# Will this change to a Trainium2 kernel pass its check?

The kernel runs 3 model parts in a row (bertl, mixerl, mpt1b) on the 8 cores of one Trainium2 chip. It is written with Tile and Bass and kept as a source tree under src/, which a build step joins into one file. The check builds it, runs it in the instruction-level simulator with the race detector on, and compares the outputs with a reference. The source before the change passes.

## The change

~~~diff
--- a/src/bertl/ffn.py
+++ b/src/bertl/ffn.py
@@ -23,7 +23,7 @@
             for b in ("hid", "part", "rcv"):
                 k.keep(f"{b}_first", k.buf(f"{b}_first"))
         for h in range(HIDDEN_TILES):
-            yield up_part(k, n, h, k["hid_first"], at, 1 if n < 2 and h else 0)
+            yield up_part(k, n, h, k["hid_first"], at, (1, 1, 0)[n])
         end = at + WIDTHS[n] // OWN
         for t in range(at, end):
             yield down(k, "first", t, "vs")
--- a/src/bertl/norm_m.py
+++ b/src/bertl/norm_m.py
@@ -6,8 +6,6 @@
     n2, y0 = k.buf(f"n2_{which}"), k.keep(f"y0_{which}", k.buf(f"y0_{which}"))
     v = total.value()
     mean, rstd = norm.stats(k, v, rows, EPS)
-    if which == "first":
-        k.stream.push(4, k.last_stats)
     norm.affine(k, y0, v, mean, rstd, k["row_gm"][:rows, :], k["row_bm"][:rows, :], n2[:rows, :])
     return Step(v=4.2)
 def first(k):
--- a/src/bertl/plan.py
+++ b/src/bertl/plan.py
@@ -47,7 +47,7 @@
     "n2_rest": Buf((64, 1024), "chan", "mffn", F32),
     "y0_first": Buf((96, 1024), "norm", "end"),
     "y0_rest": Buf((64, 1024), "chan", "end"),
-    "y0_all_first": Buf((128, 6, 1024), "p.up", "end"),
+    "y0_all_first": Buf((128, 6, 1024), "mffn", "end"),
     "y0_all_rest": Buf((128, 4, 1024), "p.up", "end"),
     "row_gm": Buf((128, 1024), "load", "mffn"),
     "row_bm": Buf((128, 1024), "load", "mffn"),
--- a/src/bertl/softmax.py
+++ b/src/bertl/softmax.py
@@ -21,7 +21,8 @@
     nc, qA, kA, ps = k.nc, k[f"qA{seg}"], k[f"kA{seg}"], k.banks.pair()
     for c in range(2):
         nc.tensor.matmul(ps[:, c, :HALF], lhsT=kA[:, h, r * 128 : (r + 1) * 128], rhs=qA[:, h, c * HALF : (c + 1) * HALF], start=True, stop=True)
-    nc.scalar.activation(out=pT[:, r, :].rearrange("p (c t) -> p c t", c=2), in_=ps[:, :, :HALF], func=ACT.Exp)
+    exp = nc.scalar.activation(out=pT[:, r, :].rearrange("p (c t) -> p c t", c=2), in_=ps[:, :, :HALF], func=ACT.Exp)
+    k.stream.push(1 if seg == 1 and (h or r > 1) else 0, exp)
     return Step(pe=0.35, s=0.7, slack=0.9)
 def weigh(k, seg, a, z, pT, mix):
     nc, vA, n = k.nc, k[f"vA{seg}"], z - a
--- a/src/common/norm.py
+++ b/src/common/norm.py
@@ -7,7 +7,7 @@
     nc, n = k.nc, v.shape[1] // CHUNK
     st, mv = k.turn("bn_stats"), k.turn("bn_mv")
     for c in range(n):
-        k.last_stats = nc.vector.bn_stats(out=st[:rows, c, :], in_=v[:, c * CHUNK : (c + 1) * CHUNK])
+        nc.vector.bn_stats(out=st[:rows, c, :], in_=v[:, c * CHUNK : (c + 1) * CHUNK])
     nc.vector.bn_aggr(out=mv[:rows, 0:2], in_=st[:rows, :n, :])
     nc.vector.tensor_scalar(out=mv[:rows, 2:3], in0=mv[:rows, 1:2], scalar1=eps, scalar2=None, op0=ALU.add)
     nc.gpsimd.tensor_tensor(out=mv[:rows, 3:4], in0=mv[:rows, 2:3], in1=k.consts.minus_half[:rows, :], op=ALU.pow)
--- a/src/mixerl/channel_ffn.py
+++ b/src/mixerl/channel_ffn.py
@@ -14,7 +14,7 @@
     for h in range(HIDDEN_TILES):
         out = hid[:, h, :, :].rearrange("p i (r q) -> p r i q", q=16)
         rhs = lambda j: every[:, :, j, :]
-        yield up_unit(k, k["w_cup"], h, n * 128, rhs, K_STEPS, out, "p (r i q) -> p r i q", dict(r=8, q=16), k["b_fold"], 1 if which == "crit" else 0)
+        yield up_unit(k, k["w_cup"], h, n * 128, rhs, K_STEPS, out, "p (r i q) -> p r i q", dict(r=8, q=16), k["b_fold"])
     for t in range(n):
         yield down_unit(k, k["w_cdown"], lambda j: hid[:, j, t, :], HIDDEN_TILES, 0, part[:, t, :], "vs" if which == "crit" else "ss")
         if which == "crit" or t == n - 1:
--- a/src/mixerl/channel_norm.py
+++ b/src/mixerl/channel_norm.py
@@ -10,7 +10,6 @@
     nc, x2, n = k.nc, k.keep("x2", k.buf("x2")), k.buf("nc")
     nc.vector.tensor_tensor(out=x2, in0=k["y0_first"], in1=k["deltaR"].rearrange("p r c -> p (r c)"), op=ALU.add)
     norm.normalize(k, n, x2, *norm.stats(k, x2, ROWS, EPS))
-    k.stream.push(2, k.last_stats)
     yield Step(v=4.5)
     ps = flip(k, n, ROWS)
     for name, lo, hi, copy in (("crit", 0, CRIT, nc.vector.tensor_copy), ("rest", CRIT, ROWS, nc.vector.tensor_copy)):
--- a/src/mixerl/token_mix.py
+++ b/src/mixerl/token_mix.py
@@ -13,8 +13,7 @@
     for j in range(HIDDEN_TILES):
         chain(k, ps[:, j, :], [(w_tu[:, r, j * 128 : (j + 1) * 128], hx[:, r, :]) for r in range(CORES)])
     for j in range(HIDDEN_TILES):
-        gelu = nc.scalar.activation(out=uT[:, j, :], in_=ps[:, j, :], func=ACT.Gelu_apprx_tanh, bias=k["b_tu"][:, j : j + 1], scale=1.0)
-    k.stream.push(2, gelu)
+        nc.scalar.activation(out=uT[:, j, :], in_=ps[:, j, :], func=ACT.Gelu_apprx_tanh, bias=k["b_tu"][:, j : j + 1], scale=1.0)
     yield Step(pe=mm(32, 128), s=1.4)
     acc, delta = k.banks.pair(), k.buf("delta")
     for i in range(6):
--- a/src/mpt1b/config.py
+++ b/src/mpt1b/config.py
@@ -3,6 +3,6 @@
 EPS = 1e-5
 ROWS = 32
 HIDDEN_TILES = 8
-K_STEPS = 16
+K_STEPS = 8
 CHUNKS, WIDTH = 4, 512
 
--- /dev/null
+++ b/src/mpt1b/fold.py
@@ -0,0 +1,14 @@
+from concourse import mybir
+from src.common.weave import Done, Idle, Need, Step
+ALU = mybir.AluOpType
+def lane(k):
+    yield Need("x1_1")
+    g, each = k["g_p"], 4
+    for j in range(8):
+        w, v = k[f"w_pup{j // each}"][:, j % each, :], k[f"w_pup{2 + j // each}"][:, j % each, :]
+        yield Idle("v")
+        k.nc.vector.tensor_scalar(out=v, in0=v, scalar1=g[:, 8 + j : 9 + j], scalar2=None, op0=ALU.mult)
+        k.nc.vector.scalar_tensor_tensor(out=w, in0=w, scalar=g[:, j : j + 1], in1=v, op0=ALU.mult, op1=ALU.add)
+        yield Step(v=1.6, slack=1.6)
+    yield Done("w_pup")
+
--- a/src/mpt1b/loads.py
+++ b/src/mpt1b/loads.py
@@ -6,9 +6,9 @@
         for n in range(4):
             t = k.keep(f"{name}{n}", k.buf(f"{name}{n}"))
             k.stream.add([Load(t[:, a : a + each, :], view[:, 2 * n * each + a : 2 * n * each + a + each, :]) for a in (0, each)])
-class Quarters:
-    def __init__(self, k, name, steps):
-        self.parts, self.each = [k[f"{name}{n}"] for n in range(4)], steps // 4
+class Parts:
+    def __init__(self, k, name, n, steps):
+        self.parts, self.each = [k[f"{name}{x}"] for x in range(n)], steps // n
     def __getitem__(self, at):
         p, j, cols = at
         return self.parts[j // self.each][p, j % self.each, cols]
--- a/src/mpt1b/mlp.py
+++ b/src/mpt1b/mlp.py
@@ -5,11 +5,12 @@
 from src.common.outputs import send_out
 from src.common.weave import Done, Need, Step, mm
 from src.mpt1b.config import CHUNKS, HIDDEN_TILES, K_STEPS, ROWS, WIDTH
-from src.mpt1b.loads import Quarters
+from src.mpt1b.loads import Parts
 def lane(k):
     yield Need("n3")
+    yield Need("w_pup")
     every, hid = k["n3_all"], k.buf("hid3T")
-    w_up, w_down = Quarters(k, "w_pup", K_STEPS), Quarters(k, "w_pdown", HIDDEN_TILES)
+    w_up, w_down = Parts(k, "w_pup", 2, K_STEPS), Parts(k, "w_pdown", 4, HIDDEN_TILES)
     for h in range(HIDDEN_TILES):
         out = hid[:, h, :, :].rearrange("p i (r q) -> p r i q", q=16)
         yield up_unit(k, w_up, h, 256, lambda j: every[:, :, j, :], K_STEPS, out, "p (r i q) -> p r i q", dict(r=8, q=16))
--- a/src/mpt1b/norm.py
+++ b/src/mpt1b/norm.py
@@ -1,4 +1,3 @@
-from concourse import mybir
 from src.common import norm
 from src.common.exchange import to_all
 from src.common.flip import flip
@@ -10,12 +9,10 @@
     norm.normalize(k, n3, v, *norm.stats(k, v, ROWS, EPS))
     yield Step(v=3.2)
     ps = flip(k, n3, ROWS)
-    for g in range(2):
-        gain = k["g_p"][:, 8 * g : 8 * g + 8].unsqueeze(2).broadcast_to([128, 8, ROWS])
-        nc.vector.tensor_tensor(out=n3T[:, 8 * g : 8 * g + 8, :], in0=ps, in1=gain, op=mybir.AluOpType.mult)
-    yield Step(pe=0.4, v=0.8)
+    nc.vector.tensor_copy(out=n3T, in_=ps)
+    yield Step(pe=0.4, v=0.4)
     every = k.keep("n3_all", k.buf("n3_all"))
     to_all(k, every.rearrange("p r j t -> p r (j t)"), n3T.rearrange("p j t -> p (j t)"), stream="n3")
     yield Done("n3_sent")
-    yield Done("n3", 2.3, 5.7)
+    yield Done("n3", 2.3, 2.8)
 
--- a/src/mpt1b/plan.py
+++ b/src/mpt1b/plan.py
@@ -1,11 +1,11 @@
 from src.common.arena import Buf
 from src.mpt1b.config import CHUNKS, ROWS, WIDTH
 BUFFERS = {
-    **{f"w_pup{n}": Buf((128, 4, 1024), "ffn", "end") for n in range(4)},
+    **{f"w_pup{n}": Buf((128, 4, 1024), "att", "end" if n < 2 else "mffn") for n in range(4)},
     **{f"w_pdown{n}": Buf((128, 2, 2048), "ffn5", "end") for n in range(4)},
     "n3": Buf((ROWS, 1024), "mffn", "mffn"),
-    "n3T": Buf((128, 16, ROWS), "mffn", "p.up"),
-    "n3_all": Buf((128, 8, 16, ROWS), "chan", "p.down"),
+    "n3T": Buf((128, 8, ROWS), "mffn", "p.up"),
+    "n3_all": Buf((128, 8, 8, ROWS), "chan", "p.down"),
     "hid3T": Buf((128, 8, 2, 128), "p.up", "p.down"),
     "part3": Buf((128, CHUNKS, 2, WIDTH), "p.down", "end"),
     "rcv3": Buf((128, CHUNKS, 2, WIDTH), "mffn", "end"),
--- a/src/schedule.py
+++ b/src/schedule.py
@@ -4,7 +4,7 @@
 from src.common.warm import warm
 from src.common.weave import Done, Idle, Need, Weaver
 from src.mixerl import channel_ffn, channel_norm, fold, loads as mloads, token_mix, token_norm
-from src.mpt1b import loads as ploads, mlp, norm as pnorm
+from src.mpt1b import fold as pfold, loads as ploads, mlp, norm as pnorm
 ENGINES = {mybir.EngineType.PE, mybir.EngineType.Activation, mybir.EngineType.DVE, mybir.EngineType.SP}
 def spine(k):
     yield from norm_m.first(k)
@@ -15,20 +15,23 @@
     yield from channel_ffn.finish(k, "crit")
     yield from pnorm.lane(k)
 def side_work(k):
+    yield Need("v1")
+    ploads.queue(k)
     yield Need("x1_0")
-    ploads.queue(k)
     yield Idle("v")
     yield mloads.prepare(k)
     yield Idle("v")
     yield fold.fold(k)
 def outputs(k):
+    y0, y1 = k.outs[0], k.outs[1]
+    yield Need("m_crit_sent")
+    gather_out(k, k.buf("y0_all_first"), k["y0_first"], y0, ((2, 1, 2), (2, 0, 2), (2, 512, 1)))
+    yield Done("y0_out", 0, 8.5)
     yield Need("y0_rest")
     yield Need("n3_sent")
     yield Need("m_rest_sent")
-    y0, y1 = k.outs[0], k.outs[1]
-    gather_out(k, k.buf("y0_all_first"), k["y0_first"], y0, ((2, 1, 2), (2, 0, 2), (2, 512, 1)))
     gather_out(k, k.buf("y0_all_rest"), k["y0_rest"], y0, ((4, 768, 1),))
-    yield Done("y0_out", 0, 14.0)
+    yield Done("y0_out", 0, 5.7)
     yield Need("y1_rest")
     gather_out(k, k.buf("y1_all_crit"), k["y1_crit"], y1, ((2, 1, 2),))
     gather_out(k, k.buf("y1_all_rest"), k["y1_rest"][32:, :], y1, ((2, 0, 2), (2, 512, 1)))
@@ -42,7 +45,7 @@
         Weaver().run([
             spine(k), tail(k), norm_m.rest(k), channel_ffn.finish(k, "rest"), outputs(k), mlp.finish(k),
             softmax.lane(k), scores.lane(k), oproj.lane(k, 0), oproj.lane(k, 1), channel_ffn.lane(k, "crit"),
-            channel_norm.residual(k), side_work(k), bffn.lane_first(k), qkv.lane(k), bffn.lane_rest(k),
+            channel_norm.residual(k), side_work(k), pfold.lane(k), bffn.lane_first(k), qkv.lane(k), bffn.lane_rest(k),
             channel_ffn.lane(k, "rest"), mlp.lane(k),
         ])
 
~~~

## Review

The diff moves the start of y0_all_first in src/bertl/plan.py from p.up to mffn and gives w_pup0 to w_pup3 the start att in src/mpt1b/plan.py. This look, from the hunk in src/bertl/plan.py, asks which other buffers are listed there and over which phases each of them lives.

~~~text
$ cat -n src/bertl/plan.py | sed -n '1,70p'
1	from src.bertl.config import HEAD, HEADS, SEG, SEG_OWN, WIDTHS
2	from src.common.arena import F32, Buf
3	A, Z = "att", "oproj"
4	BUFFERS = {
5	    "x0": Buf((128, 5, 1024), "load", "proj"),
6	    "x1": Buf((128, 5, 1024), "load", "proj"),
7	    "xT": Buf((128, 8, 2 * SEG), "load", "proj"),
8	    "zeros": Buf((128, 512), "load", "proj"),
9	    "w_q": Buf((128, 8, 128), "load", "proj"),
10	    "w_k": Buf((128, 8, 128), "load", "proj"),
11	    "w_v": Buf((128, 8, 128), "load", "proj"),
12	    "rows_a": Buf((16, 128), "load", "proj"),
13	    "rows_b": Buf((96, 128), "load", "proj"),
14	    "cols_a": Buf((128, 16), "load", "end", F32),
15	    "cols_b": Buf((128, 96), "load", "end", F32),
16	    "b_q8": Buf((128, 1), "load", "proj", F32),
17	    "qT": Buf((128, SEG), "proj", Z, slots=2),
18	    "kT": Buf((128, SEG), "proj", Z, slots=2),
19	    "qA": Buf((128, HEADS, SEG), "proj", Z, slots=2),
20	    "kA": Buf((128, HEADS, SEG), "proj", Z, slots=2),
21	    "vA": Buf((128, 5, HEADS, HEAD + 1), "proj", Z, slots=2),
22	    "mx": Buf((128, 5, HEADS, 2), "proj", Z, F32, slots=2),
23	    "mx1": Buf((128, 5, HEADS), "proj", Z, F32, slots=2),
24	    "negm": Buf((128, 5, HEADS), "proj", Z, slots=2),
25	    "pT": Buf((128, 5, SEG), "proj", Z, slots=3),
26	    "rsum": Buf((128, 3, HEADS), "proj", Z, F32, slots=4),
27	    "mix": Buf((128, 5, HEADS, HEAD), "proj", "ffn", slots=2),
28	    "mixR": Buf((SEG_OWN, 8, 128), "load", "ffn", slots=2),
29	    "mixT": Buf((128, 8, SEG_OWN), A, "ffn", slots=2),
30	    "w_o": Buf((128, 8, 1024), "load", "ffn"),
31	    "x_own": Buf((SEG_OWN + 1, 1024), "load", "ffn", slots=2),
32	    "n1": Buf((SEG_OWN, 1024), A, "ffn", slots=2),
33	    "x1_tmp": Buf((128, 8, SEG_OWN), A, "ffn", F32),
34	    **{f"x1T{n}": Buf((128, 8, w), A, "mffn" if n == 3 else "norm") for n, w in enumerate(WIDTHS)},
35	    "x1c": Buf((128, 8, 96), A, "norm"),
36	    **{f"x1_all{n}": Buf((128, 8, 8, w), A, "chan" if n == 3 else "ffn") for n, w in enumerate(WIDTHS)},
37	    "w_up": Buf((128, 8, 512), "load", "chan"),
38	    "w_down": Buf((128, 4, 1024), "load", "chan"),
39	    "row_bd": Buf((1, 1024), "load", "mffn"),
40	    "hid_first": Buf((128, 4, 6, 128), "ffn", "ffn"),
41	    "part_first": Buf((128, 6, 1024), "ffn", "norm"),
42	    "rcv_first": Buf((128, 6, 1024), "att", "norm"),
43	    "hid_rest": Buf((128, 4, 4, 128), "norm", "chan"),
44	    "part_rest": Buf((128, 4, 1024), "norm", "chan"),
45	    "rcv_rest": Buf((128, 4, 1024), "ffn5", "mffn"),
46	    "n2_first": Buf((96, 1024), "norm", "norm", F32),
47	    "n2_rest": Buf((64, 1024), "chan", "mffn", F32),
48	    "y0_first": Buf((96, 1024), "norm", "end"),
49	    "y0_rest": Buf((64, 1024), "chan", "end"),
50	    "y0_all_first": Buf((128, 6, 1024), "p.up", "end"),
51	    "y0_all_rest": Buf((128, 4, 1024), "p.up", "end"),
52	    "row_gm": Buf((128, 1024), "load", "mffn"),
53	    "row_bm": Buf((128, 1024), "load", "mffn"),
54	}
~~~

Lines 5 to 53 of src/bertl/plan.py list the phases: rcv_rest runs from ffn5 to mffn, n2_rest from chan to mffn, part_rest from norm to chan. Two of them, rcv_rest and n2_rest, still live at mffn, where y0_all_first now starts; part_rest is listed up to chan. From the import of Buf at line 2, this look asks how src/common/arena.py places buffers and whether lifetimes guard remote writes.

~~~text
$ cat -n src/common/arena.py | sed -n '1,80p'
1	from dataclasses import dataclass
2	from concourse import mybir
3	BF16, F32 = mybir.dt.bfloat16, mybir.dt.float32
4	ALIGN = 32
5	LIMIT = 206 * 1024
6	@dataclass(frozen=True)
7	class Buf:
8	    shape: tuple
9	    first: str
10	    last: str
11	    dtype: object = BF16
12	    slots: int = 1
13	    @property
14	    def slot_bytes(self):
15	        n = 2 if self.dtype == BF16 else 4
16	        for d in self.shape[1:]:
17	            n *= d
18	        return -(-n // ALIGN) * ALIGN
19	def place(buffers, moments, limit=LIMIT):
20	    when = {m: i for i, m in enumerate(moments)}
21	    span = {n: (when[b.first], when[b.last]) for n, b in buffers.items()}
22	    size = {n: b.slot_bytes * b.slots for n, b in buffers.items()}
23	    placed = {}
24	    for n in sorted(buffers, key=lambda n: (-(span[n][1] - span[n][0]), -size[n], n)):
25	        a, z = span[n]
26	        assert a <= z, f"{n} ends before it begins"
27	        taken = sorted((o, o + size[m]) for m, o in placed.items() if span[m][0] <= z and a <= span[m][1])
28	        at = 0
29	        for lo, hi in taken:
30	            if at + size[n] <= lo:
31	                break
32	            at = max(at, hi)
33	        assert at + size[n] <= limit, f"no room for {n}: {size[n]} bytes at {at}"
34	        placed[n] = at
35	    return placed
36	class Arena:
37	    def __init__(self, k, buffers, moments):
38	        self.buffers, self.at = buffers, place(buffers, moments)
39	        self.pool = k.stack.enter_context(k.tc.sbuf_pool(name="arena", bufs=1))
40	        self.made = 0
41	    def tile(self, name, slot=0):
42	        b = self.buffers[name]
43	        assert 0 <= slot < b.slots, (name, slot)
44	        self.made += 1
45	        return self.pool.tile(list(b.shape), b.dtype, offset=self.at[name] + slot * b.slot_bytes, name=f"{name}_{self.made}")
~~~

The hunks of the diff name phases such as mffn, p.up and ffn5 whose order and placement are not yet printed. This look asks where the phase names and the mixer and MPT buffers, which may share bytes with y0_all_first or with w_pup0 to w_pup3, are listed across the plans of src/.

~~~text
$ grep -rnE '"ffn5"|PHASES|Arena\(|arena\.|y0_all|SBUF_BYTES|Buf\(\(.*(chan|mffn|p\.up)' src
src/mpt1b/plan.py:5:    **{f"w_pdown{n}": Buf((128, 2, 2048), "ffn5", "end") for n in range(4)},
src/mpt1b/plan.py:6:    "n3": Buf((ROWS, 1024), "mffn", "mffn"),
src/mpt1b/plan.py:7:    "n3T": Buf((128, 16, ROWS), "mffn", "p.up"),
src/mpt1b/plan.py:8:    "n3_all": Buf((128, 8, 16, ROWS), "chan", "p.down"),
src/mpt1b/plan.py:9:    "hid3T": Buf((128, 8, 2, 128), "p.up", "p.down"),
src/mpt1b/plan.py:11:    "rcv3": Buf((128, CHUNKS, 2, WIDTH), "mffn", "end"),
src/mpt1b/plan.py:13:    "y2_all": Buf((128, 2, WIDTH), "p.up", "end", slots=CHUNKS),
src/bertl/plan.py:34:    **{f"x1T{n}": Buf((128, 8, w), A, "mffn" if n == 3 else "norm") for n, w in enumerate(WIDTHS)},
src/bertl/plan.py:36:    **{f"x1_all{n}": Buf((128, 8, 8, w), A, "chan" if n == 3 else "ffn") for n, w in enumerate(WIDTHS)},
src/bertl/plan.py:37:    "w_up": Buf((128, 8, 512), "load", "chan"),
src/bertl/plan.py:38:    "w_down": Buf((128, 4, 1024), "load", "chan"),
src/bertl/plan.py:39:    "row_bd": Buf((1, 1024), "load", "mffn"),
src/bertl/plan.py:43:    "hid_rest": Buf((128, 4, 4, 128), "norm", "chan"),
src/bertl/plan.py:44:    "part_rest": Buf((128, 4, 1024), "norm", "chan"),
src/bertl/plan.py:45:    "rcv_rest": Buf((128, 4, 1024), "ffn5", "mffn"),
src/bertl/plan.py:47:    "n2_rest": Buf((64, 1024), "chan", "mffn", F32),
src/bertl/plan.py:49:    "y0_rest": Buf((64, 1024), "chan", "end"),
src/bertl/plan.py:50:    "y0_all_first": Buf((128, 6, 1024), "p.up", "end"),
src/bertl/plan.py:51:    "y0_all_rest": Buf((128, 4, 1024), "p.up", "end"),
src/bertl/plan.py:52:    "row_gm": Buf((128, 1024), "load", "mffn"),
src/bertl/plan.py:53:    "row_bm": Buf((128, 1024), "load", "mffn"),
src/schedule.py:29:    gather_out(k, k.buf("y0_all_first"), k["y0_first"], y0, ((2, 1, 2), (2, 0, 2), (2, 512, 1)))
src/schedule.py:30:    gather_out(k, k.buf("y0_all_rest"), k["y0_rest"], y0, ((4, 768, 1),))
src/common/program.py:13:        self.arena = Arena(self, BUFFERS, MOMENTS)
src/common/program.py:24:        return self.arena.tile(name, slot)
src/common/program.py:27:        return self.arena.tile(name, n % self.arena.buffers[name].slots)
src/plan.py:6:MOMENTS = ("load", "proj", "att", "oproj", "ffn", "ffn5", "norm", "tok", "chan", "mffn", "p.up", "p.down", "end")
src/mixerl/plan.py:16:    "hx": Buf((ROWS, 8, 128), "ffn5", T),
src/mixerl/plan.py:19:    "deltaR": Buf((ROWS, 8, 128), "ffn5", C),
src/mixerl/plan.py:31:    "hid2_rest": Buf((128, 4, 4, 128), Y, "p.up"),
src/mixerl/plan.py:36:    "y1_all_crit": Buf((128, 2, 1024), "p.up", "end"),
src/mixerl/plan.py:37:    "y1_all_rest": Buf((128, 4, 1024), "p.up", "end"),
~~~

src/common/arena.py lines 24 to 34 place each buffer by longest span, and src/plan.py line 6 orders the phases, so the two diff plan changes re-place many buffers. Against LIMIT at line 5, this look asks what spans and sizes the buffers of src/mixerl/plan.py add, a file which the grep named.

~~~text
$ cat -n src/mixerl/plan.py | sed -n '1,60p'
1	from src.common.arena import F32, Buf
2	from src.mixerl.config import CRIT, ROWS
3	T, C, Y = "tok", "chan", "mffn"
4	BUFFERS = {
5	    "w_tu": Buf((ROWS, 8, 512), "load", T),
6	    "w_td": Buf((128, 4, 768), "load", T),
7	    "td_raw": Buf((2, 384), "load", "ffn"),
8	    "b_td": Buf((128, 6), "load", T, F32),
9	    "row_gt": Buf((128, 1024), "load", T),
10	    "row_bt": Buf((128, 1024), "load", T),
11	    "row_bcd": Buf((128, 1024), "load", Y),
12	    "b_c16": Buf((128, 8), "load", T),
13	    "b_fold": Buf((128, 4), "load", Y, F32),
14	    "nt": Buf((ROWS, 1024), T, T, F32),
15	    "h_t": Buf((ROWS, 1024), T, C),
16	    "hx": Buf((ROWS, 8, 128), "ffn5", T),
17	    "uT": Buf((128, 4, 128), T, C),
18	    "delta": Buf((128, 6, 128), T, C),
19	    "deltaR": Buf((ROWS, 8, 128), "ffn5", C),
20	    "x2": Buf((ROWS, 1024), C, "end", F32),
21	    "nc": Buf((ROWS, 1024), C, Y),
22	    "h2T_crit": Buf((128, 8, CRIT), C, Y),
23	    "h2T_rest": Buf((128, 8, ROWS - CRIT), C, Y),
24	    "h2_crit": Buf((128, 8, 8, CRIT), T, Y),
25	    "h2_rest": Buf((128, 8, 8, ROWS - CRIT), T, Y),
26	    "w_cup": Buf((128, 8, 512), "load", Y),
27	    "w_cdown": Buf((128, 4, 1024), "load", Y),
28	    "hid2_crit": Buf((128, 4, 2, 128), C, Y),
29	    "part2_crit": Buf((128, 2, 1024), C, Y),
30	    "rcv2_crit": Buf((128, 2, 1024), C, Y),
31	    "hid2_rest": Buf((128, 4, 4, 128), Y, "p.up"),
32	    "part2_rest": Buf((128, 4, 1024), Y, "end"),
33	    "rcv2_rest": Buf((128, 4, 1024), Y, "end"),
34	    "y1_crit": Buf((CRIT, 1024), Y, "end"),
35	    "y1_rest": Buf((ROWS, 1024), Y, "end"),
36	    "y1_all_crit": Buf((128, 2, 1024), "p.up", "end"),
37	    "y1_all_rest": Buf((128, 4, 1024), "p.up", "end"),
38	}
~~~

src/mixerl/plan.py lines 4 to 38 give the sizes and spans of the mixer; ROWS and CRIT stay unprinted. The diff hunks call gather_out and to_all, and side_work queues loads. This look asks where gather_out, to_all, queue, the stream pushes and the config widths are defined and used.

~~~text
$ grep -rnE 'def (gather_out|to_all|send_out|queue|push|add|exchange|buf|keep|turn|gather|scatter)\b|^(ROWS|CRIT|WIDTHS|SEG|SEG_OWN|HEADS|HEAD|CORES|CHUNKS|OWN|K_STEPS|HIDDEN_TILES)\b|stream\.push|gather_out\(|Done\(|Need\(' src
src/mpt1b/norm.py:8:    yield Need("y1_crit")
src/mpt1b/norm.py:19:    yield Done("n3_sent")
src/mpt1b/norm.py:20:    yield Done("n3", 2.3, 5.7)
src/mpt1b/config.py:4:ROWS = 32
src/mpt1b/config.py:5:HIDDEN_TILES = 8
src/mpt1b/config.py:6:K_STEPS = 16
src/mpt1b/config.py:7:CHUNKS, WIDTH = 4, 512
src/mpt1b/mlp.py:10:    yield Need("n3")
src/mpt1b/mlp.py:21:        yield Done(f"p{c}", 2.6, 1.5)
src/mpt1b/mlp.py:24:        yield Need(f"p{c}")
src/mpt1b/loads.py:2:def queue(k):
src/bertl/norm_m.py:10:        k.stream.push(4, k.last_stats)
src/bertl/norm_m.py:14:    yield Need("x1c2")
src/bertl/norm_m.py:15:    yield Need("first_done")
src/bertl/norm_m.py:20:        yield Need(f"b_first{n}")
src/bertl/norm_m.py:25:    yield Need("b_rest0")
src/bertl/norm_m.py:33:    yield Done("y0_rest")
src/bertl/config.py:9:K_STEPS = D // P
src/bertl/config.py:10:HEADS = 2
src/bertl/config.py:11:HEAD = 64
src/bertl/config.py:12:SEG = 640
src/bertl/config.py:13:SEG_OWN = 5 * OWN
src/bertl/config.py:16:HIDDEN_TILES = 4
src/bertl/config.py:18:WIDTHS = tuple((z - a) * OWN for _, a, z in PARTS)
src/bertl/ffn.py:17:    return Done(f"b_{which}{n}", 2.6, 1.45 * (z - a))
src/bertl/ffn.py:21:        yield Need(f"x1_{n}")
src/bertl/ffn.py:32:    yield Done("first_done")
src/bertl/ffn.py:34:    yield Need("x1_3")
src/bertl/ffn.py:35:    yield Need("b_first2")
src/bertl/ffn.py:42:    yield Need("h2_rest")
src/bertl/scores.py:8:        yield Need(f"qk{seg}")
src/bertl/scores.py:22:        yield Done(f"max{seg}", 0.1)
src/bertl/softmax.py:9:        yield Need(f"max{seg}")
src/bertl/softmax.py:14:        yield Need(f"v{seg}")
src/bertl/softmax.py:19:        yield Done(f"mix{seg}", 3.0, 1.7)
src/bertl/qkv.py:28:        yield Done(f"qk{seg}", 0.2)
src/bertl/qkv.py:31:        yield Done(f"v{seg}", 0.2)
src/bertl/oproj.py:15:    yield Need(f"mix{seg}")
src/bertl/oproj.py:38:    yield Done(f"x1_{n}", 2.6, 1.2 + width * 0.075)
src/bertl/oproj.py:43:        yield Done(f"x1c{n}", 1.5)
(86 lines in all)
~~~

The grep was cut at 40 of 86 lines, so it did not show where gather_out and push are defined; it did show that src/bertl/ffn.py line 42 needs h2_rest and line 35 needs b_first2. This look asks when rcv_rest and part_rest are made and last read there, against a y0_all_first that starts at mffn.

~~~text
$ cat -n src/bertl/ffn.py | sed -n '1,60p'
1	from src.bertl.config import HIDDEN_TILES, K_STEPS, WIDTHS
2	from src.common.exchange import to_owners
3	from src.common.ffn import down_unit, up_unit
4	from src.common.tokens import OWN
5	from src.common.weave import Done, Need
6	def up_part(k, n, h, hid, at, loads=0):
7	    x, w = k[f"x1_all{n}"], WIDTHS[n] // OWN
8	    out = hid[:, h, at : at + w, :].rearrange("p i (r q) -> p r i q", q=OWN)
9	    rhs = lambda j: x[:, :, j, :]
10	    return up_unit(k, k["w_up"], h, w * 128, rhs, K_STEPS, out, "p (r i q) -> p r i q", dict(r=8, q=OWN), k["b_up"], loads)
11	def down(k, which, t, who):
12	    hid, part = k[f"hid_{which}"], k[f"part_{which}"]
13	    return down_unit(k, k["w_down"], lambda j: hid[:, j, t, :], HIDDEN_TILES, 0, part[:, t, :], who)
14	def send(k, which, n, a, z):
15	    part, rcv = k[f"part_{which}"], k[f"rcv_{which}"]
16	    to_owners(k, rcv[:, a:z, :], part[:, a:z, :], "R (S q) i c -> S (R q) i c", stream=f"rs{n % 3}", q=OWN)
17	    return Done(f"b_{which}{n}", 2.6, 1.45 * (z - a))
18	def lane_first(k):
19	    at = 0
20	    for n in range(3):
21	        yield Need(f"x1_{n}")
22	        if n == 0:
23	            for b in ("hid", "part", "rcv"):
24	                k.keep(f"{b}_first", k.buf(f"{b}_first"))
25	        for h in range(HIDDEN_TILES):
26	            yield up_part(k, n, h, k["hid_first"], at, 1 if n < 2 and h else 0)
27	        end = at + WIDTHS[n] // OWN
28	        for t in range(at, end):
29	            yield down(k, "first", t, "vs")
30	        yield send(k, "first", n, at, end)
31	        at = end
32	    yield Done("first_done")
33	def lane_rest(k):
34	    yield Need("x1_3")
35	    yield Need("b_first2")
36	    for b in ("hid", "part", "rcv"):
37	        k.keep(f"{b}_rest", k.buf(f"{b}_rest"))
38	    for h in range(HIDDEN_TILES):
39	        yield up_part(k, 3, h, k["hid_rest"], 0)
40	    for t in range(4):
41	        yield down(k, "rest", t, "ss")
42	    yield Need("h2_rest")
43	    yield send(k, "rest", 0, 0, 4)
~~~

src/bertl/ffn.py line 42 holds the send of part_rest until h2_rest, and line 37 makes rcv_rest, part_rest and hid_rest only after b_first2. A y0_all_first that needs only m_crit_sent may thus be made while part_rest is still unsent. This look, from the MOMENTS line that the grep printed, asks which buffers src/plan.py adds.

~~~text
$ cat -n src/plan.py | sed -n '1,40p'
1	from src.bertl.plan import BUFFERS as BERTL
2	from src.common.arena import F32, Buf
3	from src.common.consts import WIDE
4	from src.mixerl.plan import BUFFERS as MIXERL
5	from src.mpt1b.plan import BUFFERS as MPT1B
6	MOMENTS = ("load", "proj", "att", "oproj", "ffn", "ffn5", "norm", "tok", "chan", "mffn", "p.up", "p.down", "end")
7	SHARED = {
8	    "eye": Buf((128, 128), "load", "end"),
9	    "picks": Buf((128, 2 * WIDE), "load", "end"),
10	    "ones": Buf((1, 128), "load", "end"),
11	    "eye_ones": Buf((81, 80), "load", "end"),
12	    "minus_half": Buf((128, 1), "load", "end", F32),
13	    "bn_stats": Buf((128, 2, 6), "load", "end", F32, slots=4),
14	    "bn_mv": Buf((128, 4), "load", "end", F32, slots=4),
15	}
16	BUFFERS = {**SHARED, **BERTL, **MIXERL, **MPT1B}
~~~

src/plan.py line 6 puts chan just before mffn, and lines 7 to 15 add the shared buffers; WIDE, OWN, PARTS and lines 12 and 14 of src/mpt1b/plan.py are unprinted. From those names and m_crit_sent in the diff, this look asks their values, who yields m_crit_sent and h2_rest, and where gather_out sits.

~~~text
$ grep -rnE 'WIDE =|^PARTS|^    \("|^(OWN|CORES|CRIT|ROWS|P|D) *=|^OWN|PARTS =|"(y2|g_p|part3|rcv3|y2_own|g_m)": Buf|"p\.down", "|Buf\(\(128, 16\)|f?"m_|"h2_|f"h2|def (gather_out|to_all|to_owners|push|keep|buf|turn|pair)\b|yield Need\("y0_|Need\(f"b_' src
src/mpt1b/config.py:4:ROWS = 32
src/mpt1b/plan.py:10:    "part3": Buf((128, CHUNKS, 2, WIDTH), "p.down", "end"),
src/mpt1b/plan.py:11:    "rcv3": Buf((128, CHUNKS, 2, WIDTH), "mffn", "end"),
src/mpt1b/plan.py:12:    "y2": Buf((ROWS, WIDTH), "p.down", "end", slots=CHUNKS),
src/bertl/norm_m.py:20:        yield Need(f"b_first{n}")
src/bertl/config.py:8:D = 1024
src/bertl/config.py:17:PARTS = ((0, 0, 3), (0, 3, 5), (1, 0, 1), (1, 1, 5))
src/bertl/plan.py:14:    "cols_a": Buf((128, 16), "load", "end", F32),
src/bertl/ffn.py:42:    yield Need("h2_rest")
src/schedule.py:25:    yield Need("y0_rest")
src/schedule.py:27:    yield Need("m_rest_sent")
src/common/tokens.py:2:P = 128
src/common/tokens.py:3:CORES = 8
src/common/tokens.py:4:OWN = P // CORES
src/common/outputs.py:14:def gather_out(k, every, mine, out, runs, stream="out"):
src/common/banks.py:8:    def pair(self):
src/common/stream.py:15:    def push(self, n, after):
src/common/exchange.py:19:def to_owners(k, dst, src, pattern, stream="main", last=False, **sizes):
src/common/exchange.py:21:def to_all(k, dst, src, pattern="R p f -> S p R f", stream="main", last=False, **sizes):
src/common/program.py:20:    def keep(self, name, tile):
src/common/program.py:23:    def buf(self, name, slot=0):
src/common/program.py:25:    def turn(self, name):
src/plan.py:6:MOMENTS = ("load", "proj", "att", "oproj", "ffn", "ffn5", "norm", "tok", "chan", "mffn", "p.up", "p.down", "end")
src/mixerl/config.py:4:ROWS = 96
src/mixerl/config.py:5:CRIT = 32
src/mixerl/plan.py:24:    "h2_crit": Buf((128, 8, 8, CRIT), T, Y),
src/mixerl/plan.py:25:    "h2_rest": Buf((128, 8, 8, ROWS - CRIT), T, Y),
src/mixerl/channel_ffn.py:9:    yield Need(f"h2_{which}")
src/mixerl/channel_ffn.py:13:    every = k[f"h2_{which}"]
src/mixerl/channel_ffn.py:23:            yield Done(f"m_{which}{t}", 2.3, 1.5 * (t + 1 - lo))
src/mixerl/channel_ffn.py:24:    yield Done(f"m_{which}_sent")
src/mixerl/channel_ffn.py:29:    yield Need(f"m_{which}{0 if which == 'crit' else z - a - 1}")
src/mixerl/channel_ffn.py:33:            yield Need(f"m_{which}{t}")
src/mixerl/channel_norm.py:17:        mine, every = k.buf(f"h2T_{name}"), k.keep(f"h2_{name}", k.buf(f"h2_{name}"))
src/mixerl/channel_norm.py:19:        to_all(k, every.rearrange("p r j t -> p r (j t)"), mine.rearrange("p j t -> p (j t)"), stream=f"h2_{name}")
src/mixerl/channel_norm.py:21:    yield Done("h2_crit", 2.3, 2.6)
src/mixerl/channel_norm.py:22:    yield Done("h2_rest", 2.6, 5.7)
src/mixerl/channel_norm.py:24:    yield Need("h2_crit")
~~~

The grep put m_crit_sent at src/mixerl/channel_ffn.py line 24, h2_rest at channel_norm.py line 22 and gather_out at src/common/outputs.py line 14. First-fit placement likely puts y0_all_first on w_down and w_up, which end at chan. From the import at src/bertl/ffn.py line 2, this look asks what handshake src/common/exchange.py puts before a peer's write lands.

~~~text
$ cat -n src/common/exchange.py | sed -n '1,60p'
1	from contextlib import nullcontext
2	from concourse import mybir
3	from src.common.routes import ARMS, engines_from, rank_of, route
4	from src.common.tokens import CORES, GROUP, OWN
5	POOL = mybir.EngineType.Pool
6	RING = 16
7	def _in_order(k):
8	    return k.tc.issue_after(k.last_send) if k.last_send is not None else nullcontext()
9	def _sems(k):
10	    return RING if k.last_send is None else 2
11	def _send(k, dst, src, stream, last, **word):
12	    with k.tc.collective(replica_groups=GROUP, shared_outs=[dst], sems=_sems(k), stream=stream) as cc:
13	        arrived, read = cc.sems[:2]
14	        with _in_order(k):
15	            inc = cc.remote_dma_broadcast_einops(dst, src, remote_sem=arrived, local_sem=read, **word)
16	        k.last_send = cc.last_trigger.ins
17	        cc.wait_inc(arrived, inc, acquire=[dst])
18	        cc.wait_inc(read, k.nc.gpsimd.remote_dma_broadcast_local_sem_inc, acquire_for_writing=[src], block_collective=last)
19	def to_owners(k, dst, src, pattern, stream="main", last=False, **sizes):
20	    _send(k, dst, src, stream, last, rearrange=pattern, sizes=sizes or None)
21	def to_all(k, dst, src, pattern="R p f -> S p R f", stream="main", last=False, **sizes):
22	    _send(k, dst, src, stream, last, repeat=pattern, sizes=sizes or None)
23	def to_first(k, every, mine, stream, last=False):
24	    with k.tc.collective(replica_groups=GROUP, shared_outs=[every], sems=2, stream=stream, alternate_barrier_sems=True) as cc:
25	        arrived, read = cc.sems
26	        tiles = every.shape[1]
27	        for arm in k.tc.SwitchCoreId([POOL], n=ARMS):
28	            r = rank_of(arm)
29	            pid, routing_id, mask = route(arm, 0)
30	            for i in range(tiles):
31	                there, here = every[r * OWN : (r + 1) * OWN, i, :], mine[i * OWN : (i + 1) * OWN, :]
32	                cc.remote_dma(there, here, remote_sem=arrived, pid=pid, routing_id=routing_id, dma_engine_mask=mask, local_sem=read)
33	            cc.wait_inc(read, tiles * mask.bit_count(), acquire_for_writing=[mine], block_collective=last)
34	            if r == 0:
35	                cc.wait_inc(arrived, tiles * sum(engines_from(arm, x) for x in range(CORES)), acquire=[every])
~~~

src/common/exchange.py lines 12 to 18 wrap each send in tc.collective with shared_outs, so likely a barrier guards the target. The diff also moves ploads.queue from x1_0 to v1, while src/mpt1b/plan.py line 5 starts w_pdown at ffn5. From the diff hunk, this look asks which tiles queue makes at once and whether w_pdown is among them.

~~~text
$ cat -n src/mpt1b/loads.py | sed -n '1,30p'
1	from src.common.stream import Load
2	def queue(k):
3	    for name, weight in (("w_pup", k.ins["mpt1b_w_up"]), ("w_pdown", k.ins["mpt1b_w_down"])):
4	        view = weight.rearrange("(j p) n -> p j n", p=128)
5	        each = view.shape[1] // 8
6	        for n in range(4):
7	            t = k.keep(f"{name}{n}", k.buf(f"{name}{n}"))
8	            k.stream.add([Load(t[:, a : a + each, :], view[:, 2 * n * each + a : 2 * n * each + a + each, :]) for a in (0, each)])
9	class Quarters:
10	    def __init__(self, k, name, steps):
11	        self.parts, self.each = [k[f"{name}{n}"] for n in range(4)], steps // 4
12	    def __getitem__(self, at):
13	        p, j, cols = at
14	        return self.parts[j // self.each][p, j % self.each, cols]
~~~

src/mpt1b/loads.py line 7 makes all eight tiles, w_pdown included, at once, now at v1 and so likely before oproj reads w_o, which lives from load to ffn and by first fit lies under w_pdown0 and w_pdown1. From pool.tile with offset at src/common/arena.py line 45, this look asks when an overlapping older tile must be released.

~~~text
$ grep -rnE 'overlap|offset=|(implicit|auto)[a-z]* releas|releas[a-z]* (when|after|at|the (old|tile|slot))|last use|reus(e|es|ed|ing) (the )?(slot|bytes|memory|space|address)|first write|stale' docs
(library or docs, not printed)
~~~

docs/trainium-docs/programming-models/02-tile.md line 48, on tiles placed with offset=, ties the wait for older tiles on the same bytes to the first write, so making w_pdown at v1 is likely harmless by itself; the first load pushed counts. From that and the pushes in the diff hunks of ffn.py and softmax.py, this look asks what steps and needs src/bertl/oproj.py prints for oproj of segment 1, where w_o is read.

~~~text
$ grep -rnE 'Step\(|Need\(|Done\(|"w_o"|"x_own"|"n1"|"mixR"|"mixT"|x1_tmp|push|def lane|for .* in range|for n, ' src/bertl/oproj.py
13:def lane(k, seg):
15:    yield Need(f"mix{seg}")
16:    mixT, w_o, own = k.buf("mixT", seg), k["w_o"], k[f"x_own{seg}"]
19:    yield Step(pe=0.4, v=0.85)
21:    for h in range(2):
23:        pairs = [(k.consts.eye_ones, own[:, cols])] + [(mixT[:, j, :], w_o[:, j, cols]) for j in range(K_STEPS)]
25:    v, n1 = acc[:N, :, :].rearrange("p h c -> p (h c)"), k.buf("n1", seg)
27:    yield Step(v=3.8)
28:    ps, tmp = flip(k, n1, N), k.buf("x1_tmp")
30:    for n, (part_seg, a, z) in enumerate(PARTS):
36:    yield Step(pe=0.2, v=0.9)
38:    yield Done(f"x1_{n}", 2.6, 1.2 + width * 0.075)
43:        yield Done(f"x1c{n}", 1.5)
~~~

src/bertl/oproj.py lines 13 to 38 show one lane per segment: w_o is read at line 23, before the x1 parts are reported at line 38; the grep did not print softmax steps. Open points include the emission orders of w_pdown loads against oproj and of y0_all_first against lane_rest. This hand-in asks whether the changed kernel passes.

## Verdict

1. The change folds w_pup on the vector engine, queues its loads at v1, shifts pushes and gathers y0_first after m_crit_sent. Making w_pdown at v1 is harmless: for tiles placed with offset=, the Tile page ties the wait for older tiles on the same bytes to the first write.
2. Placement (src/common/arena.py lines 24-34): y0_all_first (12288 bytes, mffn to end) first fits the 16384 bytes of w_down and w_up, which end at chan, so likely not on part_rest. rcv_rest still lives at mffn and cannot share.
3. Before, Need y0_rest put the gather behind lane_rest. Now it needs m_crit_sent instead, which lane_rest does not yield. In lane_rest the up and down steps (src/bertl/ffn.py lines 38-41) precede h2_rest and need b_first2 and x1_3, so the token and channel exchanges likely leave time for them. Emission order was not read: open, judged small.
4. w_pdown0 and w_pdown1 likely lie over w_o. Their loads now come with the first FFN ups. w_o is read at src/bertl/oproj.py line 23 once mix1 arrives; x1_0 comes only after a norm, a flip and 2.6 + 1.2 + 48 * 0.075 = 7.4 of modelled transfer. Segment 1 likely goes first: open, the heaviest risk.
5. The fold needs x1_1, likely after the segment 1 pushes. Eight softmax and eight FFN pushes match sixteen loads, if a push takes one load: open.
6. Semaphores: sends remain in tc.collective. Its library code was not read. On balance it passes.

Forecast: passes.

## The check

~~~text
tile_stack_bertl_mixerl_mpt1b.py: 47 modules, 1174 lines
Relative error of output 0 in the simulator: 3.813e-03
Relative error of output 1 in the simulator: 5.069e-03
Relative error of output 2 in the simulator: 5.803e-03
1 passed
~~~

## What the pass rests on

The run passed with relative errors below 0.006. The start att of w_pup0 to w_pup3 keeps the early softmax pushes off bytes of attention tiles such as kA and qA. Line 48 of docs/trainium-docs/programming-models/02-tile.md was printed cut; this look asks what happens there when an older tile is used again after an overlapping tile's first write.

~~~text
$ cat -n docs/trainium-docs/programming-models/02-tile.md | sed -n '44,75p'
(library or docs, not printed)
~~~

Line 48 of the Tile page says that the first write to a tile placed with offset= is held back until every tile written before on the same bytes has been used for the last time, so an early load is likely only delayed, unless the wait closes a cycle. A y0_all_first back at p.up would first fit over w_cdown and w_cup, at mffn. This look asks how src/mixerl/channel_ffn.py, with its rest lane, uses these two tiles after m_crit_sent.

~~~text
$ cat -n src/mixerl/channel_ffn.py | sed -n '1,50p'
1	from concourse import mybir
2	from src.common.exchange import to_owners
3	from src.common.ffn import down_unit, up_unit
4	from src.common.reduce import OwnerSum
5	from src.common.weave import Done, Need, Step
6	from src.mixerl.config import CRIT, HIDDEN_TILES, K_STEPS, ROWS
7	TILES = {"crit": (0, 2), "rest": (2, 6)}
8	def lane(k, which):
9	    yield Need(f"h2_{which}")
10	    a, z = TILES[which]
11	    n = z - a
12	    hid, part, rcv = (k.keep(f"{b}_{which}", k.buf(f"{b}_{which}")) for b in ("hid2", "part2", "rcv2"))
13	    every = k[f"h2_{which}"]
14	    for h in range(HIDDEN_TILES):
15	        out = hid[:, h, :, :].rearrange("p i (r q) -> p r i q", q=16)
16	        rhs = lambda j: every[:, :, j, :]
17	        yield up_unit(k, k["w_cup"], h, n * 128, rhs, K_STEPS, out, "p (r i q) -> p r i q", dict(r=8, q=16), k["b_fold"])
18	    for t in range(n):
19	        yield down_unit(k, k["w_cdown"], lambda j: hid[:, j, t, :], HIDDEN_TILES, 0, part[:, t, :], "vs" if which == "crit" else "ss")
20	        if which == "crit" or t == n - 1:
21	            lo = t if which == "crit" else 0
22	            to_owners(k, rcv[:, lo : t + 1, :], part[:, lo : t + 1, :], "R (S q) i c -> S (R q) i c", stream=f"rs{t % 3}", q=16)
23	            yield Done(f"m_{which}{t}", 2.3, 1.5 * (t + 1 - lo))
24	    yield Done(f"m_{which}_sent")
25	def finish(k, which):
26	    a, z = TILES[which]
27	    lo, hi = (0, CRIT) if which == "crit" else (CRIT, ROWS)
28	    yield Need("x2")
29	    yield Need(f"m_{which}{0 if which == 'crit' else z - a - 1}")
30	    rcv, total = k[f"rcv2_{which}"], OwnerSum(k, hi, z - a)
31	    for t in range(z - a):
32	        if which == "crit":
33	            yield Need(f"m_{which}{t}")
34	        yield total.add_tile(lo // 16 + t, rcv[:, t, :])
35	    y1 = k.keep(f"y1_{which}", k.buf(f"y1_{which}"))
36	    k.nc.vector.tensor_tensor(out=y1, in0=total.value(), in1=k["x2"][:hi, :], op=mybir.AluOpType.add)
37	    yield Step(v=1.3)
38	    yield Done(f"y1_{which}")
~~~

src/mixerl/channel_ffn.py lines 17 to 19 show the rest lane using w_cup and w_cdown, but these lines do not show any Pool order closing a cycle. The fold in the diff reads w_pup tiles after Need x1_1, with no printed link to the pushes. This look asks whether src/common/stream.py issues a load's write only inside push.

~~~text
$ cat -n src/common/stream.py | sed -n '1,50p'
1	from src.common.order import wait_for
2	class Load:
3	    def __init__(self, out, in_):
4	        self.out, self.in_ = out, in_
5	def issue(k, loads, engine=None, after=None):
6	    for x in loads:
7	        load = (engine or k.nc.sync).dma_start(out=x.out, in_=x.in_)
8	        if after is not None:
9	            wait_for(k, load, after, "keeps the links free")
10	class Stream:
11	    def __init__(self, k):
12	        self.k, self.queue = k, []
13	    def add(self, loads):
14	        self.queue += loads
15	    def push(self, n, after):
16	        issue(self.k, self.queue[:n], after=after)
17	        del self.queue[:n]
18	def by_partition(k, name, weight):
19	    t = k.keep(name, k.buf(name))
20	    return [Load(t, weight.rearrange("(p j) n -> p j n", p=128))]
21	def by_rows(k, name, weight, parts=1, slot=0):
22	    t = k.keep(name, k.buf(name, slot))
23	    view = weight.rearrange("(j p) n -> p j n", p=128)
24	    n = view.shape[1]
25	    step = n // parts
26	    return [Load(t[:, a : a + step, :], view[:, a : a + step, :]) for a in range(0, n, step)]
~~~

The fold of the diff also takes its gains from g_p, and src/schedule.py puts side_work, which needs v1, ahead of pfold.lane. This look asks where in src/ the gains g_p, the stream pushes and the signal v1 are set, so that an earlier fold would still find its names.

~~~text
$ grep -rnE 'g_p|stream\.push|Done\(f"v|Need\("v1"\)|Need\("x1_1"\)|Idle\(' src
src/mpt1b/fold.py:5:    yield Need("x1_1")
src/mpt1b/fold.py:6:    g, each = k["g_p"], 4
src/mpt1b/fold.py:9:        yield Idle("v")
src/bertl/norm_m.py:29:    yield Idle("v")
src/bertl/loads.py:17:    vectors |= {"b_tu": w["mixerl_b_tu0"], "g_c": w["mixerl_g_c0"], "b_c": w["mixerl_b_c0"], "b_cup": w["mixerl_b_c0up"], "g_p": w["mpt1b_g_m"]}
src/bertl/softmax.py:25:    k.stream.push(1 if seg == 1 and (h or r > 1) else 0, exp)
src/bertl/qkv.py:31:        yield Done(f"v{seg}", 0.2)
src/schedule.py:18:    yield Need("v1")
src/schedule.py:21:    yield Idle("v")
src/schedule.py:23:    yield Idle("v")
src/common/weave.py:16:class Idle(NamedTuple):
src/common/ffn.py:12:    k.stream.push(loads, gelu)
src/mixerl/channel_norm.py:24:    yield Idle("v")
~~~

src/common/stream.py lines 13 to 17 show that add only lists loads and push alone issues their DMA; src/common/ffn.py line 12 and src/bertl/softmax.py line 25 push. src/bertl/loads.py line 17 names g_p among its vectors. Does a fold that waits for v1 in place of x1_1 still find its weights written?

Need x1_1 in src/mpt1b/fold.py line 5 likely keeps the in-place fold behind the eight softmax pushes of segment 1, which likely issue the w_pup loads. Making the tiles at v1 only lists those loads in the stream. No other line of fold.py waits for them, and Tile likely cannot order a read behind a load that is issued later. With v1 as the need, the fold likely reads w_pup2 before the fifth push and the loads then overwrite folded weights, so the kernel should fail as a bad read of unwritten SBUF.

~~~diff
--- a/src/mpt1b/fold.py
+++ b/src/mpt1b/fold.py
@@ -2,7 +2,7 @@
 from src.common.weave import Done, Idle, Need, Step
 ALU = mybir.AluOpType
 def lane(k):
-    yield Need("x1_1")
+    yield Need("v1")
     g, each = k["g_p"], 4
     for j in range(8):
         w, v = k[f"w_pup{j // each}"][:, j % each, :], k[f"w_pup{2 + j // each}"][:, j % each, :]
~~~

Bad read: the fold's vector instructions read w_pup2 or w_pup0 before their loads are issued, and the check reports uninitialized or conflicting SBUF, in the build or in the run, before outputs are compared.

~~~text
tile_stack_bertl_mixerl_mpt1b.py: 47 modules, 1174 lines
E   concourse.bass_interp.WorkerFailure: Worker process crashed during simulation: 1 (exit code 1), 2 (exit code 1), 3 (exit code 1), 4 (exit code 1), 5 (exit code 1), 6 (exit code 1), 7 (exit code 1), 8 (exit code 1)
E   Worker 1 raised RuntimeError: Attempt to read data for sbuf tensor w_pup2_58_770 (id: 63) accessed memory that's potentially conflicting with
E     - x1_8_124 (debug: Some(OpDebugInfo(OpDebugInfoData { op_name: None, tensorizer_id: None, filename: Some("tile_stack_bertl_mixerl_mpt1b.py"), lineno: Some(48), bass_funcname: Some("common_arena__Arena.tile"), kernel_name: Some("test_tile_stack_bertl_mixerl_mpt1b:timed_kernel"), 
E    [len(self.mem_ids) = 154]
E   caused by RuntimeError: in instruction I-785: OpDebugInfo(OpDebugInfoData { op_name: None, tensorizer_id: None, filename: Some("tile_stack_bertl_mixerl_mpt1b.py"), lineno: Some(1044), bass_funcname: Some("mpt1b_fold__lane"), kernel_name: Some("test_tile_stack_bertl_mixerl_mpt1b:timed_kernel"), 
E   (The other workers' errors are in this exception's `raised`, and on stderr.)
1 failed
~~~

## Why

In src/common/stream.py, add lists loads and push issues their DMA, so making w_pup0 to w_pup3 at v1 writes none of them. The fold in src/mpt1b/fold.py reads and overwrites these tiles; behind Need x1_1 the changed kernel passed. With that one line turned into Need v1, all eight workers crashed, and worker 1 named mpt1b_fold__lane reading w_pup2 on bytes potentially conflicting with x1, as a read ahead of the load would. The runs do not show how many pushes came first, nor do they isolate the earlier y0_all_first, the w_pdown loads near the reads of w_o, or the moved gather. In these versions, listed w_pup tiles held when their first reader stood behind x1_1 or, before the change, behind n3, and failed when it stood behind v1.

Read before the verdict: src/bertl/plan.py:1-70, src/common/arena.py:1-80, src/mixerl/plan.py:1-60, src/bertl/ffn.py:1-60, src/plan.py:1-40, src/common/exchange.py:1-60, src/mpt1b/loads.py:1-30.
